# Will this change to a Trainium2 kernel pass its check?

The kernel runs 4 model parts in a row (lintf, samvit, mingru, tinystar) on the 8 cores of one Trainium2 chip. It is written with Tile and Bass and kept as a source tree under src/, which a build step joins into one file. The check builds it, runs it in the instruction-level simulator with the race detector on, and compares the outputs with a reference. The source before the change passes.

## The change

~~~diff
--- a/src/common/arena.py
+++ b/src/common/arena.py
@@ -7,7 +7,7 @@
     "w2": 61440,
     "w3": 11264,
     "w4": 27648,
-    "recv": 16704,
+    "recv": 13632,
     "act": 22528,
 }
 START = {}
--- a/src/common/exchange.py
+++ b/src/common/exchange.py
@@ -26,8 +26,8 @@
     if last:
         trigger.wait_op(last[-1].sem, last[-1].count, "sem-ge")
     return _track(p, arrived, trigger.ins.remote_sem_inc(), dst, sent, pool.remote_dma_broadcast_local_sem_inc, src, ready)
-def gather(p, name, every, mine, ready):
-    return _broadcast(p, name, every, mine, ready, repeat="R p f -> S p R f")
+def gather(p, name, every, mine, ready, pattern="R p f -> S p R f"):
+    return _broadcast(p, name, every, mine, ready, repeat=pattern)
 def scatter(p, name, out, mine, ready, pattern="R p S f -> S p R f", **sizes):
     return _broadcast(p, name, out, mine, ready, rearrange=pattern, sizes=sizes or None)
 def swap(p, *sends):
--- a/src/common/slots.py
+++ b/src/common/slots.py
@@ -1,7 +1,8 @@
 from src.common.arena import pack
 from src.common.isa import BF16
 PLAN = pack("recv", 0, ("l_attend", "t_sum"), [
-    ("l.states", (128, 8, 260), BF16),
+    ("l.shares", (128, 260), BF16),
+    ("l.state", (128, 4, 65), BF16),
     ("l.h2s", (128, 2, 512), BF16),
     ("l.qfar", (128, 2, 512), BF16),
     ("s.other", (128, 384), BF16),
--- a/src/lintf/attend.py
+++ b/src/lintf/attend.py
@@ -1,4 +1,5 @@
 from src.common.elu import elu1
+from src.common.isa import ALU, X
 from src.common.mm import bias_row, chain, rows_by
 from src.common.norm import centred, statistics
 from src.common.turn import bf16, scaled, turn
@@ -17,18 +18,17 @@
         src = bf16(p.bank[bank])
         for n in range(2):
             k = first + n
-            m = scaled(p, lane, t("l.hT")[:, k, :], src[:, n * 128 : n * 128 + 128],
-                       C.column(cols, C.NORM_A, k, C.GAIN), C.column(cols, C.NORM_A, k, C.BIAS), [turned, ready])
-        p.bank[bank].free = m
-        marks.append(m)
+            marks.append(scaled(p, lane, t("l.hT")[:, k, :], src[:, n * 128 : n * 128 + 128],
+                                C.column(cols, C.NORM_A, k, C.GAIN), C.column(cols, C.NORM_A, k, C.BIAS), [turned, ready]))
+        p.bank[bank].free = marks[-1]
     return marks
 def keys_values(p, hT):
     t, rows = p.t, p.t("l.rows")
     ones = p.pool.memset(t("l.v")[:, :, 64:65], 1.0)
     bias = lambda row: (*bias_row(p, rows, row, ALL, 128), p.stream.mark("l.row_k" if row == C.ROW_K else "l.rows"))
-    spin(p, 6, 2)
     kb, vb = p.bank[2], p.bank[3]
-    k = chain(p, kb.ap, rows_by(t("l.hT"), t("l.wk"), ALL) + [bias(C.ROW_K)], [hT, p.stream.mark("l.wk")])
+    steps = [(t("l.hT")[:, i, :], t("l.wk")[:, i, ALL], hT[i]) for i in (0, 2, 1, 3)]
+    k = chain(p, kb.ap, [bias(C.ROW_K)] + steps, [p.stream.mark("l.wk")])
     v = chain(p, vb.ap, rows_by(t("l.hT"), t("l.wv"), ALL) + [bias(C.ROW_V)], [p.stream.mark("l.wv")])
     spin(p, 6, 1)
     k = elu1(p, t("l.k"), kb, t("l.low"), t("l.exp"), k)
@@ -45,6 +45,7 @@
     bank.free = p.dve.after(m).tensor_copy(t("l.mine"), out)
     return bank.free
 def stage(p):
+    p.fold = p.dve.after(p.ident_ready).tensor_reduce(p.t("l.fold"), p.t("ident").rearrange("p (r q) -> p q r", r=8), X, ALU.max)
     spin(p, 6, 8, p.ident_ready)
     hT = norm(p)
     kv = keys_values(p, hT)
--- a/src/lintf/mix.py
+++ b/src/lintf/mix.py
@@ -1,3 +1,4 @@
+from src.common import exchange
 from src.common.elu import elu1
 from src.common.isa import ALU
 from src.common.mm import bias_col, bias_row, chain, cols_by, rows_by
@@ -7,25 +8,26 @@
 from src.lintf import config as C
 ALL = slice(0, 512)
 RESIDUAL = 7
-def queries(p, k):
+def queries(p):
     t, bank = p.t, p.bank[5]
     for j in range(4):
         s = slice(j * 128, j * 128 + 128)
         steps = cols_by(t("l.hT"), t("l.wq"), s) + [bias_col(p, t("l.rows"), C.ROW_Q, s, 128)]
         m = chain(p, bank.ap[:, s], steps, p.stream.mark("l.wq"))
-    return elu1(p, t("l.qT").rearrange("p j r -> p (j r)"), bank, t("l.low"), t("l.exp"), m, k)
+    return m
 def residual(p):
     t = p.t
     columns(p, t("l.cols")[:, C.NORM_M : C.BIAS_UP], [(t("l.wide_m"), FOUR)], 0, p.stream.mark("l.vec"), p.act)
     p.act.copy(t("l.cols")[:, C.BIAS_UP : C.BIAS_UP + 8], t("l.bup"))
     bias = bias_row(p, t("l.rows"), C.ROW_O, ALL, 128)
     return chain(p, p.bank[RESIDUAL].ap, [(t("ident"), t("l.x")), bias], [p.bank[RESIDUAL].free, p.stream.mark("l.rows2")], part="first")
-def summed(p, states):
+def summed(p, mine):
     t, bank = p.t, p.bank[6]
-    out = bank.ap[:, 0:260]
-    m = chain(p, out, [(t("ident"), t("l.states")[:, s, :]) for s in range(8)], [states.there, bank.free])
-    bank.free = p.act.after(m).copy(t("l.state").rearrange("p j f -> p (j f)"), out)
-    return bank.free
+    shares = exchange.scatter(p, "parts", t("l.shares"), t("l.mine").rearrange("p j f -> p (j f)"), mine, "R (S q) f -> S (R q) f", q=16)
+    q = queries(p)
+    m = p.pe.after(shares.there, p.fold, bank.free).matmul(bank.ap[0:16, 0:260], t("l.fold"), t("l.shares"), start=True, stop=True)
+    bank.free = p.dve.after(m).tensor_copy(t("l.sum"), bank.ap[0:16, 0:260])
+    return q, exchange.gather(p, "states", t("l.state").rearrange("p j f -> p (j f)"), t("l.sum"), bank.free, "R q f -> S (R q) f")
 def ratio(p, q, state):
     t, pair = p.t, p.pairs[0]
     for par in range(2):
@@ -47,13 +49,11 @@
     b = p.act.after(high).copy(t("l.mT")[:, 2:4, :], src(3))
     p.bank[2].free, p.bank[3].free = a, b
     return [a, b]
-def stage(p, k, states):
-    q = queries(p, k)
+def stage(p, k, q, states):
+    q = elu1(p, p.t("l.qT").rearrange("p j r -> p (j r)"), p.bank[5], p.t("l.low"), p.t("l.exp"), q, k)
     residual(p)
-    spin(p, 4, 5)
-    state = summed(p, states)
-    spin(p, 4, 1)
-    mT = ratio(p, q, state)
+    spin(p, 4, 4)
+    mT = ratio(p, q, states.there)
     spin(p, 4, 1)
     return chain(p, p.bank[RESIDUAL].ap, rows_by(p.t("l.mT"), p.t("l.wo"), ALL), [mT, p.stream.mark("l.wo")], part="next")
 
--- a/src/lintf/plan.py
+++ b/src/lintf/plan.py
@@ -8,6 +8,7 @@
         ("l.bup", (128, 8), BF16),
         ("l.cols", (128, 24), F32),
         ("l.rows", (5, 512), BF16),
+        ("l.fold", (128, 16), BF16),
     ]),
     *pack("w1", 0, (A, M), [
         ("l.wk", (128, 4, 512), BF16),
@@ -31,7 +32,7 @@
         ("l.k", (128, 512), BF16),
         ("l.v", (128, 8, 65), BF16),
         ("l.mine", (128, 4, 65), BF16),
-        ("l.state", (128, 4, 65), BF16),
+        ("l.sum", (16, 260), BF16),
         ("l.qT", (128, 4, 128), BF16),
         ("l.den", (128, 2, 4, 1), F32),
         ("l.mix", (128, 8, 64), BF16),
--- a/src/schedule.py
+++ b/src/schedule.py
@@ -49,11 +49,11 @@
             consts.make(p)
             nc.gpsimd.remote_dma_hostgen_rebase()
             k, mine = l_attend.stage(p)
-            states = exchange.gather(p, "states", t("l.states"), t("l.mine").rearrange("p j f -> p (j f)"), mine)
+            q, states = l_mix.summed(p, mine)
             s_attend.empty(p)
             p.stream.unpark("s.vec", "s.rows")
-            p.stream.through("s.wk", after=states.here)
-            parts = l_mlp.stage(p, l_mix.stage(p, k, states), lambda: s_attend.ahead(p), lambda: s_attend.prepare(p))
+            p.stream.through("s.wq", after=states.ready)
+            parts = l_mlp.stage(p, l_mix.stage(p, k, q, states), lambda: s_attend.ahead(p), lambda: s_attend.prepare(p))
             norm.roots(p)
             rows, ready = l_mlp.send(p, 0, side, parts[0])
             p.stream.through("s.down2", after=rows.ready)
~~~

## Review

The diff replaces one gather of l.mine by a scatter named parts, a fold and a gather named states in src/lintf/mix.py. Both go through _broadcast in src/common/exchange.py. What waits, semaphores and address checks does _broadcast set, and what are the here, there and ready marks that src/schedule.py and src/lintf/mix.py use?

~~~text
$ cat -n src/common/exchange.py | sed -n '1,60p'
1	from concourse.libnrt import CoreAddress, get_dma_mask_from_physical, logical_to_physical_core_id
2	from concourse.replica_groups import get_cc_xor_peer_info
3	from src.common.isa import GROUP
4	from src.common.lanes import Mark
5	CORES_PER_NODE = 128
6	TO_FIRST = 4 * 16 + 4 * 8
7	class Sent:
8	    def __init__(self, here, there, ready):
9	        self.here, self.there, self.ready = here, there, ready
10	def _semaphores(p, name):
11	    return [p.tc.alloc_semaphore(f"{name}_{end}", fresh=True) for end in ("in", "out")]
12	def _track(p, arrived, n, dst, sent, m, src, ready):
13	    p.foreign += [(arrived, n, dst), (sent, m, src)]
14	    return Sent(Mark(sent, m), Mark(arrived, n), flat(ready))
15	def flat(marks):
16	    if isinstance(marks, (list, tuple)):
17	        return [m for part in marks for m in flat(part)]
18	    return [] if marks is None else [marks]
19	def _broadcast(p, name, dst, src, ready, **how):
20	    arrived, sent = _semaphores(p, name)
21	    pool, last = p.nc.gpsimd, flat(ready)
22	    p.pool.after(last[:-1])
23	    if not p.entered:
24	        how["bir_kernel_barrier"], p.entered = GROUP, True
25	    trigger = pool.remote_dma_broadcast_einops(dst, src, remote_sem=arrived, local_sem=sent, **how)
26	    if last:
27	        trigger.wait_op(last[-1].sem, last[-1].count, "sem-ge")
28	    return _track(p, arrived, trigger.ins.remote_sem_inc(), dst, sent, pool.remote_dma_broadcast_local_sem_inc, src, ready)
29	def gather(p, name, every, mine, ready):
30	    return _broadcast(p, name, every, mine, ready, repeat="R p f -> S p R f")
31	def scatter(p, name, out, mine, ready, pattern="R p S f -> S p R f", **sizes):
32	    return _broadcast(p, name, out, mine, ready, rearrange=pattern, sizes=sizes or None)
33	def swap(p, *sends):
34	    ends = [_semaphores(p, name) for name, *_ in sends]
35	    pool = p.nc.gpsimd
36	    for arm in pool.switch_core_id(n=CORES_PER_NODE):
37	        peer = get_cc_xor_peer_info(arm.logical, 4)
38	        for (arrived, sent), (_, theirs, mine, ready) in zip(ends, sends):
39	            for m in flat(ready):
40	                pool.wait_ge(m.sem, m.count)
41	            pool.remote_dma(theirs, mine, remote_sem=arrived, local_sem=sent, pid=peer.peer_pid, routing_id=peer.peer_routing_id, dma_engine_mask=peer.peer_dma_mask)
42	    n = bin(peer.peer_dma_mask).count("1")
43	    return [_track(p, arrived, n, theirs, sent, n, mine, ready) for (arrived, sent), (_, theirs, mine, ready) in zip(ends, sends)]
44	def share(p, name, slots, mine, ready):
45	    ends = [_semaphores(p, f"{name}{k}") for k in range(2)]
46	    pool, sent = p.nc.gpsimd, ends[0][1]
47	    for arm in pool.switch_core_id(n=CORES_PER_NODE):
48	        peer, self_ = get_cc_xor_peer_info(arm.logical, 4), CoreAddress.from_physical(logical_to_physical_core_id(arm.logical))
49	        slot = 1 - arm.logical % 8 // 4
50	        for m in flat(ready):
51	            pool.wait_ge(m.sem, m.count)
52	        for pid, rid, mask in ((peer.peer_pid, peer.peer_routing_id, peer.peer_dma_mask), (self_.pnc, self_.rid, 0xFFFF & ~peer.peer_dma_mask)):
53	            pool.remote_dma(slots[slot], mine, remote_sem=ends[slot][0], local_sem=sent, pid=pid, routing_id=rid, dma_engine_mask=mask)
54	    n = bin(peer.peer_dma_mask).count("1")
55	    p.foreign += [(ends[k][0], n, slots[k]) for k in range(2)] + [(sent, 16, mine)]
56	    return [Mark(end[0], n) for end in ends], Mark(sent, 16)
57	def to_first(p, name, pieces, ready):
58	    arrived, sent = _semaphores(p, name)
59	    pool = p.nc.gpsimd
60	    for arm in pool.switch_core_id(n=CORES_PER_NODE):
~~~

Lines 7 to 28 show that here is the count for sent source data, there the count for arrivals, ready the marks before the trigger; the kernel barrier goes with the first broadcast. src/schedule.py now orders a stream of s.wq by ready rather than here. Which tiles of src/lintf/plan.py, a file of the diff, share space with l.mine, l.sum, l.fold and l.wq, and for how long?

~~~text
$ cat -n src/lintf/plan.py | sed -n '1,62p'
1	from src.common.arena import pack
2	from src.common.isa import BF16, F32
3	A, M, SAMVIT = "l_attend", "l_mlp", "s_mlp"
4	PLAN = [
5	    *pack("const", 1024, (A, M), [
6	        ("l.wide_a", (2, 512), BF16),
7	        ("l.wide_m", (2, 512), BF16),
8	        ("l.bup", (128, 8), BF16),
9	        ("l.cols", (128, 24), F32),
10	        ("l.rows", (5, 512), BF16),
11	    ]),
12	    *pack("w1", 0, (A, M), [
13	        ("l.wk", (128, 4, 512), BF16),
14	        ("l.wv", (128, 4, 512), BF16),
15	        ("l.wq", (128, 4, 512), BF16),
16	        ("l.wo", (128, 4, 512), BF16),
17	        ("l.up", (128, 4, 1024), BF16),
18	        ("l.down", (128, 8, 512), BF16),
19	    ]),
20	    *pack("w1", 32768, (M, SAMVIT), [
21	        ("l.q", (128, 2, 512), BF16),
22	        ("l.y", (128, 2, 512), BF16),
23	    ]),
24	    *pack("w1", 36864, (A, M), [("l.x1z", (128, 2, 512), F32)]),
25	    *pack("act", 0, (A, M), [
26	        ("l.x", (128, 512), BF16),
27	        ("l.xn", (128, 512), BF16),
28	        ("l.hT", (128, 4, 128), BF16),
29	        ("l.low", (128, 512), F32),
30	        ("l.exp", (128, 512), F32),
31	        ("l.k", (128, 512), BF16),
32	        ("l.v", (128, 8, 65), BF16),
33	        ("l.mine", (128, 4, 65), BF16),
34	        ("l.state", (128, 4, 65), BF16),
35	        ("l.qT", (128, 4, 128), BF16),
36	        ("l.den", (128, 2, 4, 1), F32),
37	        ("l.mix", (128, 8, 64), BF16),
38	        ("l.mT", (128, 4, 128), BF16),
39	        ("l.h2T", (128, 4, 128), BF16),
40	        ("l.hid", (128, 2, 8, 128), BF16),
41	    ]),
42	]
~~~

Lines 25 to 41 place l.mine and its neighbours in act for A to M, and l.sum has as many columns as the former l.state, so both need 520 bytes per row. The const block gains l.fold and recv shrinks to 13632 bytes. How does pack of src/common/arena.py align slots, what are the block sizes, and what overflow does it refuse?

~~~text
$ cat -n src/common/arena.py | sed -n '1,50p'
1	from concourse import mybir
2	from src.common.isa import BF16, F32
3	STAGES = ("l_attend", "l_mlp", "s_attend", "s_mlp", "m_scan", "m_gates", "m_mlp", "t_attend", "t_mlp", "t_sum")
4	SIZES = {
5	    "const": 19968,
6	    "w1": 49152,
7	    "w2": 61440,
8	    "w3": 11264,
9	    "w4": 27648,
10	    "recv": 16704,
11	    "act": 22528,
12	}
13	START = {}
14	for _name, _size in SIZES.items():
15	    START[_name] = sum(SIZES[k] for k in START)
16	TOTAL = sum(SIZES.values())
17	WIDTH = {BF16: 2, F32: 4}
18	def pack(region, start, span, items):
19	    out, at = [], start
20	    for name, shape, dtype in items:
21	        free = WIDTH[dtype]
22	        for n in shape[1:]:
23	            free *= n
24	        out.append((name, START[region] + at, free, shape, dtype, (STAGES.index(span[0]), STAGES.index(span[1]))))
25	        at += (free + 31) // 32 * 32
26	    assert at <= SIZES[region], f"{region}: {at} bytes packed, {SIZES[region]} in the region"
27	    return out
28	def check(plan):
29	    assert len({p[0] for p in plan}) == len(plan), "two tensors of one name"
30	    for i, (a, at, n, _, _, span) in enumerate(plan):
31	        for b, bt, m, _, _, other in plan[:i]:
32	            if at < bt + m and bt < at + n and span[0] <= other[1] and other[0] <= span[1]:
33	                raise AssertionError(f"{a} and {b} share bytes in one stage")
34	class Arena:
35	    def __init__(self, tc, plan, stack):
36	        check(plan)
37	        nc = self.nc = tc.nc
38	        base = (nc.sbuf_base + 63) // 64 * 64
39	        pad = base - nc.sbuf_base
40	        stack.enter_context(nc.sbuf_tensor("arena", [128, TOTAL + pad], mybir.dt.uint8))
41	        self.plan = {p[0]: p for p in plan}
42	        self.base, self.placed = base, {}
43	        self.pairs = [stack.enter_context(nc.psum_tensor(f"pair{i}", [128, 2, 512], F32)) for i in range(4)]
44	    def ap(self, name):
45	        if name not in self.placed:
46	            _, at, _, shape, dtype, _ = self.plan[name]
47	            self.placed[name] = self.nc.alloc_sbuf_tensor_at(name, list(shape), dtype, offset=self.base + at)
48	        t = self.placed[name]
49	        return t[tuple(slice(None) for _ in shape_of(t))]
50	def shape_of(t):
~~~

The listing closes the question on pack: slots step by 32 bytes (line 25), and line 26 refuses a block that ends past its region. The recv list of the diff in src/common/slots.py decides both the total of recv and the offsets of l.shares and l.state. Which tiles and periods stand in the list, and which other tiles does the file place in recv beside l.shares and l.state?

~~~text
$ cat -n src/common/slots.py | sed -n '1,40p'
1	from src.common.arena import pack
2	from src.common.isa import BF16
3	PLAN = pack("recv", 0, ("l_attend", "t_sum"), [
4	    ("l.states", (128, 8, 260), BF16),
5	    ("l.h2s", (128, 2, 512), BF16),
6	    ("l.qfar", (128, 2, 512), BF16),
7	    ("s.other", (128, 384), BF16),
8	    ("s.halves0", (128, 512), BF16),
9	    ("s.halves1", (128, 256), BF16),
10	    ("m.pieces", (128, 8, 160), BF16),
11	    ("m.gT", (128, 8, 40), BF16),
12	    ("t.h2s", (128, 8, 72), BF16),
13	    ("t.shares", (96, 8, 96), BF16),
14	]) + pack("const", 5504, ("l_attend", "t_sum"), [("t.all", (96, 8, 96), BF16)])
15	OUTPUTS = {"y0": (1024, 512), "y1": (512, 768), "y2": (320, 512)}
16	def gathered(p):
17	    return {n: p.nc.dram_tensor("gathered_" + n, list(s), BF16)[:, :] for n, s in OUTPUTS.items()}
18	def by_rank(gathered):
19	    return gathered.rearrange("(r p) f -> r p f", r=8)
20	def by_fours(gathered):
21	    return gathered.rearrange("(m r j) f -> r m j f", r=8, j=4)
~~~

src/common/slots.py lists recv whole for all stages; with both new tiles at 544 bytes the 13376 bytes fit in 13632. The diff of src/lintf/attend.py makes the bias row the first step of the k chain and moves the hT marks to later steps. Into which banks does norm turn its input, and do they include bank 2 of the k chain?

~~~text
$ cat -n src/lintf/attend.py | sed -n '1,60p'
1	from src.common.elu import elu1
2	from src.common.mm import bias_row, chain, rows_by
3	from src.common.norm import centred, statistics
4	from src.common.turn import bf16, scaled, turn
5	from src.common.vectors import FOUR, columns
6	from src.common.warm import spin
7	from src.lintf import config as C
8	ALL = slice(0, 512)
9	def norm(p):
10	    t, cols = p.t, p.t("l.cols")
11	    root = statistics(p, t("l.x"), [ALL], t("stat"), t("mean"), t("root")[:, 0:1], C.EPS, p.stream.mark("l.x"))
12	    xn = centred(p, t("l.xn"), t("l.x"), t("mean"), t("root")[:, 0:1], root)
13	    ready = columns(p, cols[:, 0:8], [(t("l.wide_a"), FOUR)], 7, p.stream.mark("l.wide_a"), p.act)
14	    low, high = turn(p, t("l.xn"), (0, 1), (FOUR[0:2], FOUR[2:4]), xn)
15	    marks = []
16	    for lane, bank, turned, first in ((p.dve, 0, low, 0), (p.act, 1, high, 2)):
17	        src = bf16(p.bank[bank])
18	        for n in range(2):
19	            k = first + n
20	            m = scaled(p, lane, t("l.hT")[:, k, :], src[:, n * 128 : n * 128 + 128],
21	                       C.column(cols, C.NORM_A, k, C.GAIN), C.column(cols, C.NORM_A, k, C.BIAS), [turned, ready])
22	        p.bank[bank].free = m
23	        marks.append(m)
24	    return marks
25	def keys_values(p, hT):
26	    t, rows = p.t, p.t("l.rows")
27	    ones = p.pool.memset(t("l.v")[:, :, 64:65], 1.0)
28	    bias = lambda row: (*bias_row(p, rows, row, ALL, 128), p.stream.mark("l.row_k" if row == C.ROW_K else "l.rows"))
29	    spin(p, 6, 2)
30	    kb, vb = p.bank[2], p.bank[3]
31	    k = chain(p, kb.ap, rows_by(t("l.hT"), t("l.wk"), ALL) + [bias(C.ROW_K)], [hT, p.stream.mark("l.wk")])
32	    v = chain(p, vb.ap, rows_by(t("l.hT"), t("l.wv"), ALL) + [bias(C.ROW_V)], [p.stream.mark("l.wv")])
33	    spin(p, 6, 1)
34	    k = elu1(p, t("l.k"), kb, t("l.low"), t("l.exp"), k)
35	    v = p.act.after(v).copy(t("l.v")[:, :, 0:64], vb.ap.rearrange("p (h f) -> p h f", h=8))
36	    vb.free = v
37	    return [k, v, ones]
38	def share(p, kv):
39	    t, bank = p.t, p.bank[4]
40	    out = bank.ap[:, 0:260].rearrange("p (j f) -> p j f", j=4)
41	    for h in range(8):
42	        lo = (h % 2) * 64
43	        lane = p.pe.after(kv)
44	        m = (lane if h == 7 else lane.quiet).matmul(out[lo : lo + 64, h // 2, :], t("l.k")[:, h * 64 : h * 64 + 64], t("l.v")[:, h, :], start=True, stop=True)
45	    bank.free = p.dve.after(m).tensor_copy(t("l.mine"), out)
46	    return bank.free
47	def stage(p):
48	    spin(p, 6, 8, p.ident_ready)
49	    hT = norm(p)
50	    kv = keys_values(p, hT)
51	    return kv[0], share(p, kv)
~~~

Line 14 turns the input into banks 0 and 1, and line 13 passes 7 to columns; bank 2 is not among them. The k chain of the diff passes steps whose third element is hT[i], and calls chain and bias_row, imported from src.common.mm. How does chain treat that third element, the start flag and the list of marks, and does it wait for a bank to be free?

~~~text
$ cat -n src/common/mm.py | sed -n '1,50p'
1	def chain(p, out, steps, ready=None, part=None):
2	    for i, (a, b, *marks) in enumerate(steps):
3	        last = i == len(steps) - 1
4	        lane = p.pe.after(ready, marks)
5	        m = (lane if last else lane.quiet).matmul(out, a, b, start=part != "next" and i == 0, stop=last, skip_group_check=part is not None)
6	    return m
7	def rows_by(xT, w, cols):
8	    return [(xT[:, k, :], w[:, k, cols]) for k in range(xT.shape[1])]
9	def cols_by(xT, w, cols):
10	    return [(w[:, k, cols], xT[:, k, :]) for k in range(xT.shape[1])]
11	def bias_row(p, stack, i, cols, rows):
12	    n = i + 1
13	    return (p.t("ident")[:n, i : i + 1].to_broadcast([n, rows]), stack[:n, cols])
14	def bias_col(p, stack, i, cols, rows):
15	    n = i + 1
16	    return (stack[:n, cols], p.t("ident")[:n, i : i + 1].to_broadcast([n, rows]))
~~~

In src/lintf/attend.py norm uses banks 0, 1 and 7, and chain waits per step on the marks, so the k chain bias and its four hT waits look ordered. The hazard now is l.mine or l.sum reused after its send, since the diff removes the wait for states.here. Which tiles go into act or const elsewhere, where is here waited on or p.foreign read, and is parts used as a semaphore name elsewhere?

~~~text
$ grep -rnE 'pack\("(act|const)"|\.here|foreign|"parts"|l\.states?"|p\.fold|"parts_|l\.mine|l\.sum' src
src/tinystar/plan.py:5:    *pack("const", 4608, ("s_attend", S), [
src/tinystar/plan.py:11:    *pack("const", 15616, (FIRST, S), [
src/tinystar/plan.py:32:    *pack("act", 2048, (A, S), [
src/tinystar/plan.py:47:    *pack("act", 4096, (A, S), [
src/samvit/plan.py:5:    *pack("const", 7360, (FIRST, M), [
src/samvit/plan.py:23:    *pack("act", 0, (A, M), [
src/samvit/plan.py:27:    *pack("act", 4096, (A, M), [
src/samvit/plan.py:36:    *pack("act", 11392, (A, A), [
src/samvit/plan.py:40:    *pack("act", 11392, (M, M), [
src/schedule.py:52:            states = exchange.gather(p, "states", t("l.states"), t("l.mine").rearrange("p j f -> p (j f)"), mine)
src/schedule.py:55:            p.stream.through("s.wk", after=states.here)
src/schedule.py:71:            p.dve.after(heads.here)
src/schedule.py:78:            p.stream.through("m.down0", after=[pieces.here, rows.here, rest[0].here, rest[2]])
src/schedule.py:92:            t_query.prepare(p, pieces.here)
src/schedule.py:99:                p.foreign += [(m.sem, m.count, p.gathered[name]) for m in h2s.ready]
src/common/slots.py:4:    ("l.states", (128, 8, 260), BF16),
src/common/slots.py:14:]) + pack("const", 5504, ("l_attend", "t_sum"), [("t.all", (96, 8, 96), BF16)])
src/common/consts.py:5:PLAN = pack("const", 0, (FIRST, LAST), [
src/common/exchange.py:9:        self.here, self.there, self.ready = here, there, ready
src/common/exchange.py:13:    p.foreign += [(arrived, n, dst), (sent, m, src)]
src/common/exchange.py:55:    p.foreign += [(ends[k][0], n, slots[k]) for k in range(2)] + [(sent, 16, mine)]
src/common/exchange.py:74:        p.foreign += [(arrived, len(pieces) * TO_FIRST, gathered), (sent, len(pieces) * 16, mine(0))]
src/common/program.py:34:            self.foreign = []
src/common/program.py:37:            for sem, count, ap in self.foreign:
src/mingru/plan.py:5:    *pack("const", 1024, ("s_attend", M), [
src/mingru/plan.py:24:    *pack("act", 0, (A, T), [("m.y1", (64, 768), BF16)]),
src/mingru/plan.py:25:    *pack("act", 2048, (A, M), [
src/mingru/plan.py:32:    *pack("act", 5120, (A, M), [
src/mingru/plan.py:40:    *pack("act", 12288, (A, T), [
src/lintf/mix.py:26:    m = chain(p, out, [(t("ident"), t("l.states")[:, s, :]) for s in range(8)], [states.there, bank.free])
src/lintf/mix.py:27:    bank.free = p.act.after(m).copy(t("l.state").rearrange("p j f -> p (j f)"), out)
src/lintf/mix.py:35:            m = (lane if j == 3 else lane.quiet).matmul(out[:, j, :], t("l.qT")[lo : lo + 64, j, :], t("l.state")[lo : lo + 64, j, :], start=True, stop=True)
src/lintf/plan.py:5:    *pack("const", 1024, (A, M), [
src/lintf/plan.py:25:    *pack("act", 0, (A, M), [
src/lintf/plan.py:33:        ("l.mine", (128, 4, 65), BF16),
src/lintf/plan.py:34:        ("l.state", (128, 4, 65), BF16),
src/lintf/attend.py:45:    bank.free = p.dve.after(m).tensor_copy(t("l.mine"), out)
~~~

The grep printed no other user of the name parts, and shows samvit's act blocks at 0, 4096 and 11392. By the 32-byte rounding of pack, l.mine starts at 9248 and l.sum at 9792, below the blocks at 11392; the block from 4096 may cover them. With the diff, the sent marks of parts and states are waited on by no printed line. Which samvit tiles lie at those bytes, and where does the weight s.wq that src/schedule.py names lie?

~~~text
$ cat -n src/samvit/plan.py | sed -n '1,60p'
1	from src.common.arena import pack
2	from src.common.isa import BF16, F32
3	FIRST, A, M = "l_attend", "s_attend", "s_mlp"
4	PLAN = [
5	    *pack("const", 7360, (FIRST, M), [
6	        ("s.wide", (4, 768), BF16),
7	        ("s.tall", (6, 128), BF16),
8	        ("s.cols", (128, 66), F32),
9	        ("s.bup", (128, 12), BF16),
10	        ("s.rows", (3, 768), BF16),
11	        ("s.half", (3, 768), BF16),
12	    ]),
13	    *pack("w2", 0, (FIRST, M), [
14	        ("s.wq", (128, 6, 384), BF16),
15	        ("s.wk", (128, 6, 384), BF16),
16	        ("s.wv", (128, 6, 384), BF16),
17	        ("s.own", (128, 3, 768), BF16),
18	        ("s.far", (128, 3, 768), BF16),
19	        ("s.up", (128, 6, 1536), BF16),
20	        ("s.down", (128, 12, 768), BF16),
21	    ]),
22	    *pack("w4", 18432, (FIRST, A), [("s.hank", (128, 6, 224), BF16)]),
23	    *pack("act", 0, (A, M), [
24	        ("s.xn", (128, 768), BF16),
25	        ("s.mT", (128, 3, 128), BF16),
26	    ]),
27	    *pack("act", 4096, (A, M), [
28	        ("s.hT", (128, 6, 128), BF16),
29	        ("s.qT", (128, 3, 128), BF16),
30	        ("s.kT", (128, 3, 128), BF16),
31	        ("s.v", (128, 6, 64), BF16),
32	        ("s.top", (128, 2, 3), F32),
33	        ("s.pr", (128, 2, 3, 128), BF16),
34	        ("s.prT", (128, 2, 3, 128), BF16),
35	    ]),
36	    *pack("act", 11392, (A, A), [
37	        ("s.shifted", (128, 2, 3, 128), F32),
38	        ("s.inverse", (128, 3, 128), F32),
39	    ]),
40	    *pack("act", 11392, (M, M), [
41	        ("s.xh", (128, 768), F32),
42	        ("s.h2T", (128, 6, 128), BF16),
43	        ("s.hid", (128, 12, 128), BF16),
44	        ("s.part", (128, 768), BF16),
45	    ]),
46	]
~~~

By this listing s.pr and s.prT lie at the bytes of l.mine and l.sum, and s.wq lies first in w2. What sits between the states gather and the next exchanges in src/schedule.py, near the diff's hunk, and in which order do the stages, heads, rows and stream marks run?

~~~text
$ cat -n src/schedule.py | sed -n '26,84p'
26	from src.tinystar import query as t_query
27	from src.tinystar import total as t_total
28	PLAN = [*consts.PLAN, *slots.PLAN, *l_plan.PLAN, *s_plan.PLAN, *m_plan.PLAN, *t_plan.PLAN]
29	def fill(p, core):
30	    s_small, s_weights = s_loads.batches(p, core)
31	    m_small, gates, m_wo, m_mlp_weights = m_loads.batches(p)
32	    t_small, keys, values, t_first, t_late = t_loads.batches(p, core)
33	    for small in (s_small, m_small, t_small):
34	        p.stream.park(small)
35	    for batches in (s_weights, gates, keys, m_wo, m_mlp_weights, t_first, values, t_late):
36	        p.stream.add(batches)
37	def run(tc, ins, outs):
38	    with ExitStack() as stack, tc.manual_schedule():
39	        p = Program(tc, ins, outs, PLAN, stack)
40	        t, nc = p.t, p.nc
41	        p.stream.add(l_loads.batches(p))
42	        side = nc.vector.snap(nc.vector.partition_id() // 4)
43	        p.gathered = slots.gathered(p)
44	        with p.section("stack"):
45	            p.stream.through("l.rows2")
46	            core = nc.sync.partition_id()
47	            fill(p, core)
48	            norm.roots(p)
49	            consts.make(p)
50	            nc.gpsimd.remote_dma_hostgen_rebase()
51	            k, mine = l_attend.stage(p)
52	            states = exchange.gather(p, "states", t("l.states"), t("l.mine").rearrange("p j f -> p (j f)"), mine)
53	            s_attend.empty(p)
54	            p.stream.unpark("s.vec", "s.rows")
55	            p.stream.through("s.wk", after=states.here)
56	            parts = l_mlp.stage(p, l_mix.stage(p, k, states), lambda: s_attend.ahead(p), lambda: s_attend.prepare(p))
57	            norm.roots(p)
58	            rows, ready = l_mlp.send(p, 0, side, parts[0])
59	            p.stream.through("s.down2", after=rows.ready)
60	            late = lambda: rest.extend(l_mlp.send(p, 1, side, parts[1]))
61	            rest = []
62	            qk, v = s_attend.stage(p, l_mlp.output(p, 0, ready), late)
63	            folds = m_windows.prepare(p)
64	            mT = s_scores.stage(p, qk, v)
65	            (heads,) = exchange.swap(p, ("heads", t("s.other"), t("s.mT").rearrange("p j r -> p (j r)"), mT))
66	            p.stream.through("m.gate1", after=heads.ready)
67	            s_mlp.early(p, mT)
68	            own = lambda rank: t("l.y")[:, 1 - rank // 4, :]
69	            first_out = [(slots.by_rank(p.gathered["y0"]), own)]
70	            other_work = lambda: rest.append(exchange.to_first(p, "y0", first_out, l_mlp.output(p, 1, rest[1])))
71	            p.dve.after(heads.here)
72	            halves, tails = s_mlp.stage(p, heads, other_work)
73	            p.stream.through("m.up0", after=halves.ready)
74	            ready = m_windows.ahead(p)
75	            piece = m_windows.stage(p, folds, ready, halves.there)
76	            p.act.engine.preload_act_table(FN.Silu)
77	            pieces = exchange.gather(p, "pieces", t("m.pieces"), t("m.piece").rearrange("p k r -> p (k r)"), piece)
78	            p.stream.through("m.down0", after=[pieces.here, rows.here, rest[0].here, rest[2]])
79	            y1 = m_windows.rows(p, tails.there)
80	            t_query.ahead(p)
81	            p.dve.after(p.stream.mark("t.vec")).tensor_scalar(t("t.eighth"), t("t.rows")[0:2, :], 0.125, None, ALU.mult)
82	            t_keys.turn(p, range(0, 5), (4, 5, 6, 7))
83	            warm.spin(p, 1, 2)
84	            g = m_scan.stage(p, pieces, ready)
~~~

With the 32-byte steps of pack, l.mine holds act bytes 9248 to 9768 and l.sum 9792 to 10312; s.pr spans 7968 to 9504 and s.prT 9504 to 11040, so both cover sent data. Line 55 tied s.wk to states.here; the diff ties s.wq to ready. s_scores.stage follows qk: who writes s.pr and s.prT in src/samvit/scores.py, and after which marks?

~~~text
$ cat -n src/samvit/scores.py | sed -n '1,60p'
1	from src.common.isa import ALU, FN, X
2	from src.common.turn import bf16
3	from src.common.warm import spin
4	from src.samvit.attend import EVEN, ODD
5	MIX, SUMS = 7, 3
6	def scores(p, par, qk):
7	    t, lo, bank = p.t, par * 64, p.bank[(EVEN, ODD)[par]]
8	    for j in range(3):
9	        lane = p.pe.after(qk)
10	        m = (lane if j == 2 else lane.quiet).matmul(bank.ap[:, j * 128 : j * 128 + 128], t("s.qT")[lo : lo + 64, j, :], t("s.kT")[lo : lo + 64, j, :], start=False, stop=True, skip_group_check=True)
11	    return m
12	def weights(p, par, m):
13	    t, bank = p.t, p.bank[(EVEN, ODD)[par]]
14	    s = bank.ap[:, 0:384].rearrange("p (j r) -> p j r", j=3)
15	    top, shifted = t("s.top")[:, par, :], t("s.shifted")[:, par, :, :]
16	    m = p.dve.after(m).tensor_reduce(top, s, X, ALU.max)
17	    m = bank.free = p.dve.after(m).tensor_tensor(shifted, s, top.rearrange("p (j a) -> p j a", a=1).to_broadcast([128, 3, 128]), ALU.subtract)
18	    return p.act.after(m).activation(t("s.pr")[:, par, :, :], shifted, FN.Exp)
19	def turned(p, par, m):
20	    t, bank = p.t, p.bank[par]
21	    dst = bf16(bank)[:, 0:384].rearrange("p (j r) -> p j r", j=3)
22	    for j in range(3):
23	        lane = p.pe.after(m, bank.free)
24	        k = (lane if j == 2 else lane.quiet).transpose(dst[:, j, :], t("s.pr")[:, par, j, :], t("ident"))
25	    bank.free = p.dve.after(k).tensor_copy(t("s.prT")[:, par, :, :], dst) if par == 0 else p.act.after(k).copy(t("s.prT")[:, par, :, :], dst)
26	    return bank.free
27	def stage(p, qk, v):
28	    t = p.t
29	    raw = [scores(p, par, qk) for par in range(2)]
30	    spin(p, 4, 3)
31	    raised = [weights(p, par, raw[par]) for par in range(2)]
32	    ready = [turned(p, par, raised[par]) for par in range(2)]
33	    spin(p, 4, 1)
34	    ones, marks = t("ones").to_broadcast([128, 64]), []
35	    for name in (SUMS, MIX):
36	        out = p.bank[name].ap[:, 0:384].rearrange("p (j r) -> p j r", j=3)
37	        for par in range(2):
38	            for j in range(3):
39	                lane = p.pe.after(ready[par], v, p.bank[name].free)
40	                a = ones if name == SUMS else t("s.v")[:, 2 * j + par, :]
41	                last = par == 1 and j == 2
42	                m = (lane if last else lane.quiet).matmul(out[par * 64 : par * 64 + 64, j, :], a, t("s.prT")[:, par, j, :], start=True, stop=True)
43	        marks.append(m)
44	    inverse, view = t("s.inverse"), lambda b: p.bank[b].ap[:, 0:384].rearrange("p (j r) -> p j r", j=3)
45	    m = p.bank[SUMS].free = p.act.after(marks[0]).activation(inverse, view(SUMS), FN.Ln)
46	    m = p.act.after(m).activation(inverse, inverse, FN.Exp, scale=-1.0)
47	    p.bank[MIX].free = p.dve.after(marks[1], m).tensor_tensor(t("s.mT"), view(MIX), inverse, ALU.mult)
48	    return p.bank[MIX].free
~~~

Lines 18 and 25 write s.pr and s.prT after qk and bank marks; with the diff no printed wait names states.here, and the par 0 half of s.prT, 9504 to 10272, covers most of l.sum. An all-core exchange before qk could likely still order it. Do l_mlp send and output in src/lintf, called at lines 58 and 62 of src/schedule.py, use an all-core exchange or only a pair?

~~~text
$ grep -rnE 'exchange\.|def (send|output)|ready|return' src/lintf/mlp.py
31:    return marks
38:    return chain(p, part.ap, steps, part.free)
43:    there, here = exchange.share(p, "h2", [t("l.h2s")[:, k, :] for k in range(2)], t("l.h2T").rearrange("p k r -> p (k r)"), h2)
51:    return [product(p, slot, there[slot]) for slot in range(2)]
52:def send(p, slot, side, part):
57:    (sent,) = exchange.swap(p, (f"q{slot}", t("l.qfar")[:, slot, :], t("l.q")[:, slot, :], bank.free))
58:    return sent, [sent.there, bank.free]
59:def output(p, slot, ready):
61:    return p.dve.after(ready).tensor_tensor(t("l.y")[:, s, :], t("l.q")[:, s, :], t("l.qfar")[:, s, :], ALU.add)
~~~

The grep puts a swap (line 57) in send, a share (line 43) before it and no exchange in output. p.foreign, from the earlier grep, takes the sent mark with its source tile and is looped over in src/common/program.py line 37. Does that loop make later writers of the tile's bytes wait, or does it act at the end of the run?

~~~text
$ cat -n src/common/program.py | sed -n '18,62p'
18	        self.pairs = self.arena.pairs
19	        self.bank = [Bank(self.pairs[i // 2][:, i % 2, :]) for i in range(8)]
20	        self.stream = Stream(self)
21	        self.entered = False
22	    def t(self, name):
23	        return self.arena.ap(name)
24	    @contextmanager
25	    def section(self, name):
26	        done = {}
27	        EPOCH[0] += 1
28	        with self.tc.tile_critical(name=name, done=done):
29	            for lane in self.lanes.values():
30	                lane.begin()
31	            for bank in self.bank:
32	                bank.free = None
33	            self.stream.begin()
34	            self.foreign = []
35	            yield
36	            self.stream.finish(done)
37	            for sem, count, ap in self.foreign:
38	                done.setdefault((sem, count), []).append(whole(ap))
39	            for lane in self.lanes.values():
40	                assert lane.covered, f"{name}: the last instructions of {lane.name} raise nothing"
41	                if lane.count:
42	                    done.setdefault((lane.sem, lane.count), []).extend(whole(a) for a in lane.touched.values())
43	def whole(ap):
44	    t = ap.tensor
45	    return t[tuple(slice(None) for _ in t.shape)]
~~~

The grep of src/lintf/mlp.py shows swap at line 57 in send and share at line 43 before it; in src/common/exchange.py swap goes to the peer, share to the peer and the core itself; src/common/program.py lines 37 to 38 only register p.foreign when the section ends. The reuse of l.sum thus has no printed order. Open: the einops library code, stream order inside the loader, and queue order of the detector. Does the check report a race?

## Verdict

1. The change sends l.mine by a scatter, folds it into l.sum and gathers l.sum into l.state.
2. Space: recv needs 13376 of 13632 bytes by src/common/slots.py with the diff's two 544-byte tiles; l.fold ends the const block at 4256, before 4608. Closed by the rounding in src/common/arena.py line 25.
3. The k chain: norm uses banks 0, 1 and 7, the chain bank 2, and src/common/mm.py line 4 waits on each step's marks. Closed on these lines.
4. Source reuse: l.sum holds act bytes 9792 to 10312. s.prT holds 9504 to 11040 and is written at src/samvit/scores.py line 25. The arena check compares stages, so it accepts this.
5. Before, line 55 of src/schedule.py held the s.wk load for states.here, the completion of the send; the projections and then s.pr and s.prT likely followed that load. Now s.wq waits for states.ready, which is only the copy into l.sum, before the send.
6. Later exchanges before s.prT are share and swap, src/lintf/mlp.py lines 43 and 57, with the peer and the core itself. They do not show that the other six cores' copies were read. p.foreign acts at the section's end.
7. l.mine is likely ordered through the states arrivals from all cores; l.sum is not. Open: the einops library, the stream loader and the detector's queue order. The missing wait weighs most: data race.

Forecast: data race.

## The check

~~~text
tile_stack_lintf_samvit_mingru_tinystar.py: 46 modules, 1712 lines
E   concourse.bass_interp.WorkerRaceCondition: Worker process crashed during simulation: 1 (exit code 1), 2 (exit code 1), 3 (exit code 1), 4 (exit code 1), 5 (exit code 1), 6 (exit code 1), 7 (exit code 1), 8 (exit code 1)
E   Worker 1 raised bass_rust.RaceCondition: Single-core race (core 0)
E   WRITE(timed_kernel/s.prT_2216) without proper synchronization with prior op READ(timed_kernel/l.sum_305) that updates states_out to 16, but this WRITE only waited on states_out >= 0. The prior op reads the source of core 0's remote-DMA group 1: 8 of 8 directions arrived; core 0 semaphore 139: arrival value 2, this WRITE is ordered after 16; core 3 semaphore 139: arrival value 2, this WRITE is ordered after 0; core 4 semaphore 139: arrival value 2, this WRITE is ordered after 16; core 1 semaphore 139: arrival value 2, this WRITE is ordered after 0; core 7 semaphore 139: arrival value 4, this WRITE is ordered after 0; core 5 semaphore 139: arrival value 4, this WRITE is ordered after 0; core 2 semaphore 139: arrival value 4, this WRITE is ordered after 0; core 6 semaphore 139: arrival value 4, this WRITE is ordered after 0 (semaphore values counted in increments since the start of the program).
E   Prior Instruction I-308 :  PL RemoteDMABroadcastHostgenTriggerAnt wait:S[lane_dve]>=10 out=[dt.bfloat16@timed_kernel/l.state_307_set:[[260, 128], [1, 260]]] in=[dt.bfloat16@timed_kernel/l.sum_305_set:[[260, 16], [1, 260]]] contiguous_bytes=520 remote_sem=139 remote_sem_name=states_in local_sem_update=SyncUpdate(sync_type='semaphore', id=140, ant_name='states_out', update_mode='sem-add-imm', update_value=16, update_reg=None) src_stride_d=0 src_stride_i=262144 src_stride_j=0 dst_stride_s=4194304 dst_stride_i=262144 dst_stride_j=0 dim_i=16 dim_j=1 dst_shared=False cce=0 cce_dtype=0 replica_group_size=8 port_peer_only=False  layer=timed_kernel
E   Current Instruction I-2217 : DVE TensorCopy wait:S[lane_pe]>=56 out=[dt.bfloat16@timed_kernel/s.prT_2216_set:[[768, 128], [1, 384]]] in=[dt.bfloat16@pair0_set:[[2048, 128], [1, 384]]]  update:S[lane_dve]++1 layer=timed_kernel
E   Prior READ AP: PhysicalAccessPattern(ap=[[260, 16], [1, 260]], offset=0, dtype=dt.bfloat16, dynamic_ap_info=None, memref='timed_kernel/l.sum_305', memsetref='timed_kernel/l.sum_305_set', shape_register=None, bass_ap=None)
E   Current WRITE AP: PhysicalAccessPattern(ap=[[768, 128], [1, 384]], offset=0, dtype=dt.bfloat16, dynamic_ap_info=None, memref='timed_kernel/s.prT_2216', memsetref='timed_kernel/s.prT_2216_set', shape_register=None, bass_ap=None)
E   Shadow view of prior READ:183
E   Shadow view of current WRITE:557
E   Prior Instruction Traceback:
E     File "test_sim_stack_lintf_samvit_mingru_tinystar.py", line 1161, in test_tile_stack_lintf_samvit_mingru_tinystar
E       _rtest()
E     File "test_sim_stack_lintf_samvit_mingru_tinystar.py", line 867, in test_tile_stack_lintf_samvit_mingru_tinystar
E       _ret = tile_stack_lintf_samvit_mingru_tinystar_kernel(tc, ins, outs)
E     File "src/main.py:16, in tile_stack_lintf_samvit_mingru_tinystar_kernel
E       schedule__run(tc, ins, outs)
E     File "src/schedule.py:52, in schedule__run
E       q, states = lintf_mix__summed(p, mine)
E     File "src/lintf/mix.py:30, in lintf_mix__summed
E       return q, common_exchange__gather(p, "states", t("l.state").rearrange("p j f -> p (j f)"), t("l.sum"), bank.free, "R q f -> S (R q) f")
E     File "src/common/exchange.py:30, in common_exchange__gather
E       return common_exchange___broadcast(p, name, every, mine, ready, repeat=pattern)
E     File "src/common/exchange.py:25, in common_exchange___broadcast
E       trigger = pool.remote_dma_broadcast_einops(dst, src, remote_sem=arrived, local_sem=sent, **how)
E     File "concourse/bass.py", line 830, in remote_dma_broadcast_einops
E   Current Instruction Traceback:
E     File "test_sim_stack_lintf_samvit_mingru_tinystar.py", line 1161, in test_tile_stack_lintf_samvit_mingru_tinystar
E       _rtest()
E     File "test_sim_stack_lintf_samvit_mingru_tinystar.py", line 867, in test_tile_stack_lintf_samvit_mingru_tinystar
E       _ret = tile_stack_lintf_samvit_mingru_tinystar_kernel(tc, ins, outs)
E     File "src/main.py:16, in tile_stack_lintf_samvit_mingru_tinystar_kernel
E       schedule__run(tc, ins, outs)
E     File "src/schedule.py:64, in schedule__run
E       mT = samvit_scores__stage(p, qk, v)
E     File "src/samvit/scores.py:32, in samvit_scores__stage
E       ready = [samvit_scores__turned(p, par, raised[par]) for par in range(2)]
E     File "src/samvit/scores.py:25, in samvit_scores__turned
E       bank.free = p.dve.after(k).tensor_copy(t("s.prT")[:, par, :, :], dst) if par == 0 else p.act.after(k).copy(t("s.prT")[:, par, :, :], dst)
E     File "src/common/lanes.py:38, in <lambda>
...
E     File "src/common/lanes.py:30, in issue
E       inst = getattr(self.engine, op)(*args, **how)
E   caused by RuntimeError: in instruction I-2217: OpDebugInfo(OpDebugInfoData { op_name: None, tensorizer_id: None, filename: Some("tile_stack_lintf_samvit_mingru_tinystar.py"), lineno: Some(94), bass_funcname: Some("common_lanes__Lane.issue"), kernel_name: Some("test_tile_stack_lintf_samvit_mingru_tinystar:timed_kernel"), 
E   (The other workers' errors are in this exception's `raised`, and on stderr.)
1 failed
~~~

## Finding the cause

The output confirms the race: the DVE write of s.prT at src/samvit/scores.py line 25 was ordered only after states_out at 0, with six cores' arrivals also at 0. The old order went through the s.wk load at line 55 of src/schedule.py. In which order does samvit queue s.wq, s.wk, s.wv and s.down2, and which code waits on their stream marks?

~~~text
$ grep -rnE '"s\.(wq|wk|wv|own|far|up|down|down2|hank)' src
src/samvit/mlp.py:18:        steps += [(t("s.mT")[:, k, :], t("s.own")[:, k, cols], mT) for k in range(3)]
src/samvit/mlp.py:19:        chain(p, out, steps, [p.bank[2].free, p.bank[3].free, p.stream.mark("s.own")], part="first")
src/samvit/mlp.py:23:    return [chain(p, out, [(other[:, k, :], t("s.far")[:, k, C.COLS[c]]) for k in range(3)], [heads.there, p.stream.mark("s.far")], part="next") for c, out in enumerate(halves(p, RESIDUAL))]
src/samvit/mlp.py:52:    hid = up_gelu(p, t("s.hid"), t("s.h2T"), t("s.up"), t("s.cols"), C.BIAS_UP, (0, 1, 6, 7), h2, [p.stream.mark("s.up0", "s.up1", "s.up2")] * 3, units=hidden(12))
src/samvit/mlp.py:57:        steps += [(t("s.hid")[:, j, :], t("s.down")[:, j, C.COLS[c]], hid[j], p.stream.mark(f"s.down{j // 4}")) for j in range(12)]
src/samvit/plan.py:14:        ("s.wq", (128, 6, 384), BF16),
src/samvit/plan.py:15:        ("s.wk", (128, 6, 384), BF16),
src/samvit/plan.py:16:        ("s.wv", (128, 6, 384), BF16),
src/samvit/plan.py:17:        ("s.own", (128, 3, 768), BF16),
src/samvit/plan.py:18:        ("s.far", (128, 3, 768), BF16),
src/samvit/plan.py:19:        ("s.up", (128, 6, 1536), BF16),
src/samvit/plan.py:20:        ("s.down", (128, 12, 768), BF16),
src/samvit/plan.py:22:    *pack("w4", 18432, (FIRST, A), [("s.hank", (128, 6, 224), BF16)]),
src/samvit/loads.py:17:        Batch("s.hank", [(t("s.hank")[0:32, :, :], bass.AP(i("pos_bias").tensor, 384, [[1, 32], [1023, 6], [1, 224]]))]),
src/samvit/loads.py:21:        Batch("s.own", pieces(t("s.own"), pick(half), 0, 3)),
src/samvit/loads.py:22:        Batch("s.far", pieces(t("s.far"), pick(1 - half), 0, 3)),
src/samvit/loads.py:23:        *[Batch(f"s.up{c}", pieces(t("s.up"), up, 2 * c, 2 * c + 2)) for c in range(3)],
src/samvit/loads.py:24:        *[Batch(f"s.down{c}", pieces(t("s.down"), down, 4 * c, 4 * c + 4, 2)) for c in range(3)],
src/samvit/attend.py:12:    m = p.pool.after(m).memset(p.t("s.hank")[32:64, :, :], 0.0)
src/samvit/attend.py:13:    p.empty = p.pool.after(m).memset(p.t("s.hank")[64:128, :, :], 0.0)
src/samvit/attend.py:23:    steps = [(t("flip")[:, c : c + 128], t("s.hank")[:, par::2, c : c + 128]) for c in range(0, 128, 32)]
src/samvit/attend.py:24:    chain(p, bank.ap[:, 0:384], steps, [ready, bank.free, p.empty, p.stream.mark("s.hank")], part="first")
src/samvit/attend.py:48:        q = chain(p, qb.ap[:, 0:128], cols_by(t("s.hT"), t("s.wq"), s), [hT, p.stream.mark("s.wq"), qb.free])
src/samvit/attend.py:50:        k = chain(p, kb.ap[:, 0:128], cols_by(t("s.hT"), t("s.wk"), s), [p.stream.mark("s.wk"), kb.free])
src/samvit/attend.py:53:    v = chain(p, vb.ap[:, 0:384], rows_by(t("s.hT"), t("s.wv"), slice(0, 384)) + [bias_row(p, t("s.rows"), C.ROW_V, slice(0, 384), 128)], [p.stream.mark("s.wv", "s.rows"), vb.free])
src/schedule.py:55:            p.stream.through("s.wq", after=states.ready)
src/schedule.py:59:            p.stream.through("s.down2", after=rows.ready)
src/lintf/mlp.py:44:    p.stream.through("s.far", after=h2)
~~~

The grep shows no batch line for s.wq, s.wk or s.wv, so the order of these loads is still open. The calls p.stream.through, mark and unpark act on the stream of loads, and through takes after marks. Which file defines them, and which lines take after as an argument?

~~~text
$ grep -rnE 'def (through|mark|unpark|park|add|begin|finish|after|issue)|class (Stream|Lane|Mark)' src/common
src/common/stream.py:8:class Stream:
src/common/stream.py:14:    def begin(self):
src/common/stream.py:16:    def add(self, batches):
src/common/stream.py:18:    def through(self, name, after=None):
src/common/stream.py:25:    def park(self, batches):
src/common/stream.py:27:    def unpark(self, *names):
src/common/stream.py:34:    def issue(self, batch):
src/common/stream.py:54:    def mark(self, *names):
src/common/stream.py:56:    def finish(self, done):
src/common/lanes.py:2:class Mark:
src/common/lanes.py:10:class Lane:
src/common/lanes.py:15:    def begin(self):
src/common/lanes.py:17:    def after(self, *marks):
src/common/lanes.py:25:    def issue(self, op, marked, args, how):
~~~

The grep shows that s.wk's mark gates the k chain at src/samvit/attend.py line 50, and that src/lintf/mlp.py line 44 issues loads up to s.far with after h2. The stream is defined in src/common/stream.py from line 8 on. Does through make every engine that issues loads wait on the after marks, and how does it bound the batches issued?

~~~text
$ cat -n src/common/stream.py | sed -n '1,70p'
1	from src.common.isa import F32
2	from src.common.lanes import Mark
3	RING = 32
4	IN_FLIGHT = 4_000_000
5	class Batch:
6	    def __init__(self, name, loads, queue="sync"):
7	        self.name, self.loads, self.queue = name, loads, queue
8	class Stream:
9	    def __init__(self, program):
10	        self.nc = program.nc
11	        self.ring = [program.tc.alloc_semaphore(f"load{i}") for i in range(RING)]
12	        self.order, self.issued, self.parked = [], 0, {}
13	        self.begin()
14	    def begin(self):
15	        self.count, self.live, self.done, self.flying = [0] * RING, {}, [], []
16	    def add(self, batches):
17	        self.order += batches
18	    def through(self, name, after=None):
19	        self.hold(after)
20	        while True:
21	            batch = self.order.pop(0)
22	            self.issue(batch)
23	            if batch.name == name:
24	                return
25	    def park(self, batches):
26	        self.parked |= {b.name: b for b in batches}
27	    def unpark(self, *names):
28	        for name in names:
29	            self.issue(self.parked.pop(name))
30	    def hold(self, marks):
31	        for mark in marks if isinstance(marks, list) else [marks]:
32	            if mark is not None:
33	                self.nc.sync.wait_ge(mark.sem, mark.count)
34	    def issue(self, batch):
35	        self.live[batch.name] = self.load(batch.loads, getattr(self.nc, batch.queue))
36	    def load(self, loads, engine):
37	        slot = self.issued % RING
38	        self.issued += 1
39	        if self.count[slot]:
40	            engine.wait_ge(self.ring[slot], self.count[slot])
41	        self.count[slot] += 16 * len(loads)
42	        mark = Mark(self.ring[slot], self.count[slot])
43	        if engine is self.nc.sync:
44	            self.make_room(sum(size_of(dst) for dst, _ in loads), mark)
45	        for dst, src in loads:
46	            engine.dma_start(out=dst, in_=src).then_inc(self.ring[slot], 16)
47	        self.done += [(mark, dst) for dst, _ in loads]
48	        return mark
49	    def make_room(self, size, mark):
50	        while self.flying and sum(n for n, _ in self.flying) + size > IN_FLIGHT:
51	            _, oldest = self.flying.pop(0)
52	            self.nc.sync.wait_ge(oldest.sem, oldest.count)
53	        self.flying.append((size, mark))
54	    def mark(self, *names):
55	        return [self.live.get(n) for n in names]
56	    def finish(self, done):
57	        for mark, ap in self.done:
58	            t = ap.tensor
59	            done.setdefault((mark.sem, mark.count), []).append(t[tuple(slice(None) for _ in t.shape)])
60	def size_of(ap):
61	    n = 4 if ap.dtype == F32 else 2
62	    for k in ap.shape:
63	        n *= k
64	    return n
~~~

The listing shows that through calls hold (line 19) and then issues batches in order up to the named one (lines 20 to 24). The grep pointed to src/samvit/loads.py for the load batches, where s.wk was not in the printed matches. In which order does that file add the s.wq, s.wk, s.wv, s.own and s.far batches?

~~~text
$ cat -n src/samvit/loads.py | sed -n '1,28p'
1	from concourse import bass
2	from src.common.stream import Batch
3	from src.common.vectors import column_load, pieces, tall_loads, tiled, wide_loads
4	from src.samvit import config as C
5	def batches(p, core):
6	    i, t = (lambda n: p.ins["samvit_" + n]), p.t
7	    half = core // 4
8	    halves = i("w_o").rearrange("(a k p) n -> a p k n", a=2, p=128)
9	    pick = lambda a: halves[bass.ds(a, 1), :, :, :].rearrange("a p k n -> (a p) k n")
10	    up, down = tiled(i("w_up")), tiled(i("w_down"))
11	    w = lambda name, src: Batch("s." + name, list(zip((t("s." + name)[:, 0:4, :], t("s." + name)[:, 4:6, :]), tiled(i(src), joined=True))))
12	    small = [
13	        Batch("s.vec", wide_loads([i(n) for n in C.WIDE], t("s.wide")) + tall_loads([i(n) for n in C.TALL], t("s.tall")) + [column_load(i("b_up"), t("s.bup"))]),
14	        Batch("s.rows", wide_loads([i(n) for n in C.ROWS], t("s.rows"))),
15	    ]
16	    return small, [
17	        Batch("s.hank", [(t("s.hank")[0:32, :, :], bass.AP(i("pos_bias").tensor, 384, [[1, 32], [1023, 6], [1, 224]]))]),
18	        w("wq", "w_q"),
19	        w("wk", "w_k"),
20	        w("wv", "w_v"),
21	        Batch("s.own", pieces(t("s.own"), pick(half), 0, 3)),
22	        Batch("s.far", pieces(t("s.far"), pick(1 - half), 0, 3)),
23	        *[Batch(f"s.up{c}", pieces(t("s.up"), up, 2 * c, 2 * c + 2)) for c in range(3)],
24	        *[Batch(f"s.down{c}", pieces(t("s.down"), down, 4 * c, 4 * c + 4, 2)) for c in range(3)],
25	    ]
~~~

The grep places Lane.after at line 17 and Lane.issue at line 25 of src/common/lanes.py. A guard may be added with after alone, as line 71 of src/schedule.py does on p.dve. How does after carry the marks to the next instruction of that engine?

~~~text
$ cat -n src/common/lanes.py | sed -n '1,55p'
1	EPOCH = [0]
2	class Mark:
3	    def __init__(self, sem, count):
4	        self.sem, self.count, self.epoch = sem, count, EPOCH[0]
5	class Quiet:
6	    def __init__(self, lane):
7	        self.lane = lane
8	    def __getattr__(self, op):
9	        return lambda *args, **how: self.lane.issue(op, False, args, how)
10	class Lane:
11	    def __init__(self, name, engine, sem):
12	        self.name, self.engine, self.sem = name, engine, sem
13	        self.quiet = Quiet(self)
14	        self.begin()
15	    def begin(self):
16	        self.count, self.covered, self.seen, self.touched = 0, True, {}, {}
17	    def after(self, *marks):
18	        for m in marks:
19	            if isinstance(m, (list, tuple)):
20	                self.after(*m)
21	            elif m is not None and m.epoch == EPOCH[0] and self.seen.get(id(m.sem), 0) < m.count:
22	                self.engine.wait_ge(m.sem, m.count)
23	                self.seen[id(m.sem)] = m.count
24	        return self
25	    def issue(self, op, marked, args, how):
26	        for a in (*args, *how.values()):
27	            tensor = getattr(a, "tensor", None)
28	            if tensor is not None and tensor.name not in self.touched:
29	                self.touched[tensor.name] = a
30	        inst = getattr(self.engine, op)(*args, **how)
31	        self.covered = marked
32	        if not marked:
33	            return None
34	        inst.then_inc(self.sem, 1)
35	        self.count += 1
36	        return Mark(self.sem, self.count)
37	    def __getattr__(self, op):
38	        return lambda *args, **how: self.issue(op, True, args, how)
~~~

Lane.after puts a wait_ge on its own engine (line 22) for a mark of the epoch whose count it has not yet waited for (line 21). The grep pointed to src/lintf/mlp.py line 44, which streams samvit loads to s.far with after h2 beside the share at line 43. Where do these lines stand, and could a states.here wait join them?

~~~text
$ cat -n src/lintf/mlp.py | sed -n '18,62p'
18	    spin(p, 2, 2, after=p.steps[0])
19	    spin(p, 2, 2, after=p.steps[1])
20	    xn = centred(p, t("l.xn"), bank.ap, t("mean"), t("root")[:, 0:1], root)
21	    bank.free = xn
22	    low, high = turn(p, t("l.xn"), (4, 5), (FOUR[0:2], FOUR[2:4]), xn)
23	    marks = []
24	    for lane, b, turned, first in ((p.dve, 4, low, 0), (p.act, 5, high, 2)):
25	        for n in range(2):
26	            k = first + n
27	            m = scaled(p, lane, t("l.h2T")[:, k, :], bf16(p.bank[b])[:, n * 128 : n * 128 + 128],
28	                       C.column(cols, C.NORM_M, k, C.GAIN), C.column(cols, C.NORM_M, k, C.BIAS), turned)
29	        p.bank[b].free = m
30	        marks.append(m)
31	    return marks
32	def product(p, slot, there):
33	    t, part = p.t, p.bank[PARTS[slot]]
34	    landed = [p.stream.mark("l.up")] * 2
35	    xT = t("l.h2s")[:, slot, :].rearrange("p (k r) -> p k r", k=4)
36	    hid = up_gelu(p, t("l.hid")[:, slot, :, :], xT, t("l.up"), t("l.cols"), C.BIAS_UP, (0, 1), there, landed, units=hidden(8))
37	    steps = [(t("l.hid")[:, slot, j, :], t("l.down")[:, j, :], hid[j], p.stream.mark(f"l.down{j // 4}")) for j in range(8)]
38	    return chain(p, part.ap, steps, part.free)
39	def stage(p, x1, gap, behind):
40	    t, bank = p.t, p.bank[RESIDUAL]
41	    spin(p, 2, 2)
42	    h2 = norm(p, x1, gap)
43	    there, here = exchange.share(p, "h2", [t("l.h2s")[:, k, :] for k in range(2)], t("l.h2T").rearrange("p k r -> p (k r)"), h2)
44	    p.stream.through("s.far", after=h2)
45	    m = chain(p, bank.ap, [bias_row(p, t("l.rows"), C.ROW_DOWN, ALL, 128)], bank.free, part="next")
46	    bank.free = p.residual = p.act.after(m).copy(t("l.x1z")[:, 0, :], bank.ap)
47	    behind()
48	    spin(p, 2, 2)
49	    pace(p, 2, 3, t("l.xn"), h2)
50	    p.dve.after(here)
51	    return [product(p, slot, there[slot]) for slot in range(2)]
52	def send(p, slot, side, part):
53	    t, bank = p.t, p.bank[PARTS[slot]]
54	    own = 1 - side if slot == 0 else side
55	    residual = t("l.x1z")[:, bass.ds(own, 1), :].rearrange("p a n -> p (a n)")
56	    bank.free = p.dve.after(part, p.residual, p.empty).tensor_tensor(t("l.q")[:, slot, :], bank.ap, residual, ALU.add)
57	    (sent,) = exchange.swap(p, (f"q{slot}", t("l.qfar")[:, slot, :], t("l.q")[:, slot, :], bank.free))
58	    return sent, [sent.there, bank.free]
59	def output(p, slot, ready):
60	    t, s = p.t, slice(slot, slot + 1)
61	    return p.dve.after(ready).tensor_tensor(t("l.y")[:, s, :], t("l.q")[:, s, :], t("l.qfar")[:, s, :], ALU.add)
~~~

src/common/stream.py lines 30 to 33 make the sync queue wait on the marks, and src/samvit/loads.py lines 17 to 20 put s.wk directly after s.wq, so a hold on states.here after line 55 precedes the s.wk load. Only worker 1's error is printed so far. Which write and prior operation do the other workers name in check.log?

~~~text
$ grep -rnE 'without proper synchronization|raised bass_rust|not ordered' check.log
574:E   Worker 1 raised bass_rust.RaceCondition: Single-core race (core 0)
575:E   WRITE(timed_kernel/s.prT_2216) without proper synchronization with prior op READ(timed_kernel/l.sum_305) that updates states_out to 16, but this WRITE only waited on states_out >= 0. The prior op reads the source of core 0's remote-DMA group 1: 8 of 8 directions arrived; core 0 semaphore 139: arrival value 2, t
~~~

The grep finds worker 1's error alone, a write of s.prT against the read of l.sum by the states send. The patch keeps the early s.wq load and makes the sync queue wait for states.here after it, before the s.wk load. Does the check pass with that wait, or does another access, such as a reuse of l.mine, then appear?

The race is between the states broadcast, which reads l.sum (act bytes 9792 to 10312), and the copy at src/samvit/scores.py line 25 into s.prT (9504 to 11040). The send brings states_out to 16, and the write was ordered after it only at 0. Before the change, through("s.wk", after=states.here) made the sync queue wait for the sent count before s.wq and s.wk were loaded; the k chain at src/samvit/attend.py line 50 waits for s.wk, and the scores follow qk. The change's line 55 waits for states.ready, the DVE copy into l.sum, and so drops that link. The counts put the write after the arrivals at core 0 and core 4 alone, likely through the core's own wait for states.there and the pairwise share and swap. In src/lintf/mlp.py line 44 s.wk is then loaded after h2, without that wait.

~~~diff
--- a/src/schedule.py
+++ b/src/schedule.py
@@ -53,6 +53,7 @@
             s_attend.empty(p)
             p.stream.unpark("s.vec", "s.rows")
             p.stream.through("s.wq", after=states.ready)
+            p.stream.hold(states.here)
             parts = l_mlp.stage(p, l_mix.stage(p, k, q, states), lambda: s_attend.ahead(p), lambda: s_attend.prepare(p))
             norm.roots(p)
             rows, ready = l_mlp.send(p, 0, side, parts[0])
~~~

The check likely passes: the s.wk load now follows states_out at 16, and through the k chain and the scores both halves of s.prT follow it. l.mine is likely ordered by the states arrivals from all cores.

~~~text
tile_stack_lintf_samvit_mingru_tinystar.py: 46 modules, 1713 lines
Relative error of output 0 in the simulator: 3.418e-03
Relative error of output 1 in the simulator: 4.466e-03
Relative error of output 2 in the simulator: 5.448e-03
Relative error of output 3 in the simulator: 6.459e-03
1 passed
~~~

## Why

The states gather sends l.sum, whose act bytes 9792 to 10312 lie inside those of s.prT. In the changed src/schedule.py the sync queue waits for states.ready, the copy into l.sum, before loading s.wq, and no wait on states.here precedes the s.wk load. Worker 1 reported the s.prT write at src/samvit/scores.py line 25 against that send's read of l.sum, with states_out waited on only to 0. Adding p.stream.hold(states.here) between the s.wq and s.wk loads, and nothing else, made the check pass; the k chain at src/samvit/attend.py line 50 waits for s.wk.

Reuse of the states gather's source bytes by s.prT held where the sync queue waited for states.here before loading s.wk (before the change and in the version that passed), and failed where that wait was missing.

Read before the verdict: src/common/exchange.py:1-60, src/lintf/plan.py:1-62, src/common/arena.py:1-50, src/common/slots.py:1-40, src/lintf/attend.py:1-60, src/common/mm.py:1-50, src/samvit/plan.py:1-60, src/schedule.py:26-84, src/samvit/scores.py:1-60, src/common/program.py:18-62.
